# Will this change to a Trainium2 kernel pass its check?

The kernel runs 3 model parts in a row (dcn, ernie, nllbd) on the 8 cores of one Trainium2 chip. It is written with Tile and Bass and kept as a source tree under src/, which a build step joins into one file. The check builds it, runs it in the instruction-level simulator with the race detector on, and compares the outputs with a reference. The source before the change passes.

## The change

~~~diff
--- a/src/common/exchange.py
+++ b/src/common/exchange.py
@@ -8,33 +8,45 @@
 DIE = 4
 MASKS = (0x000F, 0x00F0, 0x0F00, 0xF000)
 ARMS = 256
+LATEST = 6
 class Exchange:
     def __init__(self, k, cc):
-        self.k, self.cc, self.free = k, cc, list(cc.sems)
+        self.k, self.cc, self.free, self.reading = k, cc, list(cc.sems), []
+    def _semaphores(self):
+        self.settle(LATEST)
+        return self.free.pop(0), self.free.pop(0)
+    def settle(self, keep=0):
+        while len(self.reading) > keep:
+            sem, inc, src = self.reading.pop(0)
+            self.cc.wait_inc(sem, inc, acquire_for_writing=[src], block_collective=True)
     def _send(self, dst, src, **how):
-        sem = self.free.pop(0)
-        inc = self.cc.remote_dma_broadcast_einops(dst, src, remote_sem=sem, **how)
+        sem, read = self._semaphores()
+        inc = self.cc.remote_dma_broadcast_einops(dst, src, remote_sem=sem, local_sem=read, **how)
+        self.reading.append((read, self.k.nc.gpsimd.remote_dma_broadcast_local_sem_inc, src))
         self.cc.wait_inc(sem, inc, acquire=[dst])
     def gather(self, dst, src, pattern=GATHER, **sizes):
         self._send(dst, src, repeat=pattern, **({"sizes": sizes} if sizes else {}))
     def scatter(self, dst, src, pattern=SCATTER, **sizes):
         self._send(dst, src, rearrange=pattern, **({"sizes": sizes} if sizes else {}))
-    def _to_die(self, dst, part):
-        sem = self.free.pop(0)
+    def _to_die(self, dst, part, src):
+        sem, read = self._semaphores()
         for arm in self.k.tc.SwitchCoreId([mybir.EngineType.Pool], n=ARMS):
             me, transfers = arm.logical % DIE, []
             for mate in range(DIE):
                 peer = get_cc_xor_peer_info(arm.logical, me ^ mate, node_id_4=arm.node_id_4)
                 to = bass.Dst(dst[:, me, :], rid=peer.peer_routing_id, pnc=peer.peer_pid, write_sem=sem.sem)
                 transfers.append(bass.RemoteDMATransfer(dma_engine_mask=MASKS[mate], src=part(mate), dst=to))
-            self.cc.remote_dma_fused(transfers)
-        self.cc.wait_inc(sem, 16, acquire=[dst])
+            self.cc.remote_dma_fused(transfers, local_sem=read)
+        self.reading.append((read, 16, src[:]))
+        self.cc.wait_inc(sem, 16, acquire=[dst[:]])
     def die_scatter(self, dst, src):
-        self._to_die(dst, lambda mate: src[:, mate, :])
+        self._to_die(dst, lambda mate: src[:, mate, :], src)
     def die_gather(self, dst, src):
-        self._to_die(dst, lambda mate: src)
+        self._to_die(dst, lambda mate: src[:], src)
 @contextmanager
 def opened(k, transfers, outs, dies_only=False):
-    with k.tc.collective(replica_groups=GROUP, sems=transfers, shared_outs=outs, alternate_barrier_sems=dies_only) as cc:
-        yield Exchange(k, cc)
+    with k.tc.collective(replica_groups=GROUP, sems=2 * transfers, shared_outs=outs, alternate_barrier_sems=dies_only) as cc:
+        ex = Exchange(k, cc)
+        yield ex
+        ex.settle()
 
--- a/src/dcn/cross.py
+++ b/src/dcn/cross.py
@@ -10,7 +10,7 @@
         acc = k.arena.bank("acc", [P, 512], F32)
         accumulate(k, acc[:], [(w[:, c, P * q : P * (q + 1)], x[:, c, :]) for c in range(8)])
         out = by_owner(z[:, :, P * q : P * (q + 1)])
-        k.nc.scalar.activation(out, split(acc[:]), ACT.Identity, bias=bias[:, q : q + 1])
+        mark(k, "z", k.nc.scalar.activation(out, split(acc[:]), ACT.Identity, bias=bias[:, q : q + 1]))
     ex.die_scatter(k.arena["dcn.z_all"], z)
 def begin(k):
     z, x0, x1 = k.arena["dcn.z_all"][:].rearrange("p r (q t) -> p (r q) t", q=2), k.arena["dcn.x"], k.arena["dcn.x1"]
--- a/src/dcn/plan.py
+++ b/src/dcn/plan.py
@@ -4,23 +4,23 @@
 COLUMNS = [("dcn_b_c0", 2), ("dcn_b_d1", 4), ("dcn_b_d2", 8)]
 ROWS = [[("dcn_b_c1", 0)], [("dcn_b_c2", 0)], [("dcn_b_d3", 0)], [("dcn_b_n", 0)], [("dcn_g_n", 0)]]
 LOADS = [
-    Load("dcn.w_c0", "dcn_w_c0", (P, 8, 256), "dcn.x", "dcn.deep1"),
+    Load("dcn.w_c0", "dcn_w_c0", (P, 8, 256), "start", "dcn.deep1"),
     Load("dcn.w_d1", "dcn_w_d1", (P, 8, 512), "dcn.x", "dcn.deep1", parts=2),
     Load("dcn.w_d2", "dcn_w_d2", (P, 4, 1024), "dcn.x", "dcn.deep2"),
     Load("dcn.w_c1", "dcn_w_c1", (P, 8, 1024), "dcn.x", "dcn.cross1", parts=2),
-    Load("dcn.w_c2", "dcn_w_c2", (P, 8, 1024), "dcn.x", "dcn.out", parts=2),
-    Load("dcn.w_d3", "dcn_w_d3", (P, 8, 1024), "dcn.x", "dcn.out", parts=2),
+    Load("dcn.w_c2", "dcn_w_c2", (P, 8, 1024), "dcn.deep1", "dcn.out", parts=2, after="z"),
+    Load("dcn.w_d3", "dcn_w_d3", (P, 8, 1024), "dcn.deep1", "dcn.out", parts=2),
 ]
 BUFFERS = [b for load in LOADS for b in load.buffers()] + [
     Buf("dcn.x", (P, 1024), "start", "dcn.out"),
     Buf("dcn.xT", (P, 8, P), "start", "dcn.cross1"),
-    Buf("dcn.z", (P, 4, 256), "dcn.deep1", "dcn.cross1"),
+    Buf("dcn.z", (P, 4, 256), "dcn.deep1", "dcn.out"),
     Buf("dcn.z_all", (P, 4, 256), "start", "dcn.cross1"),
     *(Buf(f"dcn.x_die{b}", (P, 1024), "start", "dcn.x") for b in range(4)),
     Buf("dcn.xT_die", (P, 8, 512), "dcn.x", "dcn.deep1"),
     Buf("dcn.h1T", (P, 4, 512), "dcn.deep1", "dcn.deep2"),
-    Buf("dcn.part0", (P, 4, 512), "dcn.deep2", "dcn.cross1"),
-    Buf("dcn.part1", (P, 4, 512), "dcn.deep2", "dcn.cross1"),
+    Buf("dcn.part0", (P, 4, 512), "dcn.deep2", "dcn.out"),
+    Buf("dcn.part1", (P, 4, 512), "dcn.deep2", "dcn.out"),
     Buf("dcn.part_all0", (P, 4, 512), "start", "dcn.out"),
     Buf("dcn.part_all1", (P, 4, 512), "start", "dcn.out"),
     Buf("dcn.h2T", (P, 8, P), "dcn.out", "dcn.out"),
--- a/src/dcn/x.py
+++ b/src/dcn/x.py
@@ -1,9 +1,10 @@
 import concourse.bass as bass
 from src.common.evac import copy
+from src.common.exchange import DIE
 from src.common.matmul import turn_chunks
 from src.common.shapes import P
 def load_die(k):
-    die = k.nc.sync.partition_id() // 4
+    die = k.nc.sync.partition_id() // DIE
     for g in range(8):
         dst = k.arena[f"dcn.x_die{g // 2}"][64 * (g % 2) : 64 * (g % 2 + 1), :]
         k.nc.sync.dma_start(out=dst, in_=k.ins["dcn_x"][bass.ds(die * 64 + P * g, 64), :])
--- a/src/ernie/plan.py
+++ b/src/ernie/plan.py
@@ -13,6 +13,7 @@
     Load("ernie.w_up", "ernie_w_up", (P, 8, 384), "dcn.cross1", "ernie.ffn2", after="c1"),
     Load("ernie.w_down", "ernie_w_down", (P, 3, 1024), "dcn.cross1", "ernie.ffn2", after="c1"),
 ]
+LAST = "ernie.out2"
 WOVEN = ("nllbd.memory", "ernie.attn0", "ernie.attn1")
 BUFFERS = [b for load in LOADS for b in load.buffers()] + [
     Buf("ernie.angles", (P, 2, 6, 64), "start", "dcn.deep2"),
@@ -30,15 +31,15 @@
         Buf(f"ernie.mix{b}", (P, 2, 256), f"ernie.attn{b}", f"ernie.attn{b}"),
         *(Buf(f"ernie.probs{b}{h}", (P, 256 * b + 256), f"ernie.attn{b}", f"ernie.attn{b}") for h in range(2)),
         *(Buf(f"ernie.probsT{b}{l}", (P, 2 * b + 2, 2, P), f"ernie.attn{b}", f"ernie.attn{b}") for l in range(2)),
-        Buf(f"ernie.in{b}", (P, 256), "dcn.hand", f"ernie.attn{b}"),
+        Buf(f"ernie.in{b}", (P, 256), "dcn.hand", LAST),
         Buf(f"ernie.in_all{b}", (P, 8, 256), "dcn.hand", f"ernie.attn{b}"),
-        Buf(f"ernie.o_send{b}", (P, 8, 256), f"ernie.attn{b}", f"ernie.mid{b}"),
+        Buf(f"ernie.o_send{b}", (P, 8, 256), f"ernie.attn{b}", LAST),
         Buf(f"ernie.o_all{b}", (P, 8, 256), "dcn.hand", f"ernie.mid{b}"),
         Buf(f"ernie.mid{b}", (P, 256), f"ernie.mid{b}", f"ernie.out{b}", F32),
-        Buf(f"ernie.h{b}", (P, 256), f"ernie.mid{b}", f"ernie.ffn{b}"),
+        Buf(f"ernie.h{b}", (P, 256), f"ernie.mid{b}", LAST),
         Buf(f"ernie.h_all{b}", (P, 8, 256), "dcn.hand", f"ernie.ffn{b}"),
-        Buf(f"ernie.d_send{b}", (P, 8, 256), f"ernie.ffn{b}", f"ernie.out{b}"),
+        Buf(f"ernie.d_send{b}", (P, 8, 256), f"ernie.ffn{b}", LAST),
         Buf(f"ernie.d_all{b}", (P, 8, 256), "dcn.hand", f"ernie.out{b}"),
-        Buf(f"ernie.y{b}", (32, 1024), f"ernie.out{b}", f"ernie.out{b}"),
+        Buf(f"ernie.y{b}", (32, 1024), f"ernie.out{b}", LAST),
     ]
 
--- a/src/schedule.py
+++ b/src/schedule.py
@@ -18,6 +18,7 @@
 ]
 def _start(k):
     k.nc.scalar.preload_act_table_set("natural_log_exp_and_others")
+    k.stream.advance("start")
     dcn_x.load_die(k)
     k.vec.load(k.nc.scalar)
     rope.load(k)
@@ -30,6 +31,7 @@
         dcn_x.turn_die(k)
         k.vec.turn()
         cross.first(k, ex)
+        at("dcn.deep1")
         deep.first(k)
         dcn_x.turn_own(k)
         deep.second(k, ex)
@@ -51,7 +53,8 @@
     at("dcn.hand")
     with opened(k, len(_received(k)), _received(k)) as ex:
         hand.send(k, ex, ss)
-        hand.gather(k, ex, 1)
+        for j in range(3):
+            hand.gather(k, ex, j)
         at("nllbd.memory")
         run(qkv.block(k, 0))
         at("ernie.attn0")
@@ -67,19 +70,17 @@
         _second_block(k, ex, w)
         _third_block(k, ex, w)
         w.add(n=nllbd.layer(k, ex, at))
-        w.play("ama mam aqaqa oooO")
+        w.play("am am am aq aq A O")
         at("ernie.attn1")
-        w.play("qqQ bmbM b xb X bB ttT")
-        hand.gather(k, ex, 0)
-        w.play("fff r")
+        w.play("q Q b m b M x b X b B T")
+        k.late.turn()
+        hand.gather(k, ex, 3)
+        w.play("f")
         at("ernie.ffn0")
-        w.play("fffF rrrR yY")
-        k.late.turn()
+        w.play("ff r fffF rr R y Y")
         w.play("pP")
-        hand.gather(k, ex, 2)
         at("ernie.out0")
-        w.play("cc n gc n c n g n c n C n gg uu n uU gG n z n Z n vvv n s n S n vv n v V n h n H nnN")
-        hand.gather(k, ex, 3)
+        w.play("cc n g n c n n c n c n gg C n uu U g n g n n g n n G n Z n s S n vv n v n v n vv V n h H N")
         w.finish()
 def _second_block(k, ex, w):
     w.add(
~~~

## Review

The diff adds at("dcn.deep1") in src/schedule.py, moves hand.gather and k.late.turn, and changes the play strings. This look opens the first 80 lines of the schedule before the change. In which order do the stages, exchanges and play letters stand, and how many transfers does each exchange open?

~~~text
$ cat -n src/schedule.py | sed -n '1,80p'
1	from src.common import consts
2	from src.common.exchange import opened
3	from src.common.fibers import Weave, run
4	from src.common.shapes import BF16
5	from src.dcn import cross, deep, hand
6	from src.dcn import out as dcn_out
7	from src.dcn import x as dcn_x
8	from src.ernie import attention, attn_out, ffn, mid, qkv, rope
9	from src.ernie import out as ernie_out
10	from src.ernie.config import BLOCKS
11	from src.nllbd import flow as nllbd
12	from src.nllbd import memory
13	ORDER = [
14	    ("start", "dcn.x"), ("dcn.deep1",), ("dcn.deep2",), ("dcn.cross1",), ("dcn.out",), ("dcn.hand",), ("nllbd.memory",), ("ernie.attn0",),
15	    ("ernie.attn1", "ernie.mid0"), ("ernie.attn2", "ernie.ffn0", "ernie.mid1"),
16	    ("ernie.out0", "ernie.ffn1", "ernie.mid2", "ernie.out1", "ernie.ffn2", "ernie.out2", "nllbd.self", "nllbd.self_out",
17	     "nllbd.cross", "nllbd.cross_out", "nllbd.ffn", "nllbd.out"),
18	]
19	def _start(k):
20	    k.nc.scalar.preload_act_table_set("natural_log_exp_and_others")
21	    dcn_x.load_die(k)
22	    k.vec.load(k.nc.scalar)
23	    rope.load(k)
24	    k.stream.advance("dcn.x")
25	    consts.build(k)
26	    dcn_x.load_own(k)
27	def _dcn(k, at):
28	    received = [k.arena[f"dcn.{n}"][:] for n in ("z_all", "part_all0", "part_all1")]
29	    with opened(k, len(received), received, dies_only=True) as ex:
30	        dcn_x.turn_die(k)
31	        k.vec.turn()
32	        cross.first(k, ex)
33	        deep.first(k)
34	        dcn_x.turn_own(k)
35	        deep.second(k, ex)
36	        rope.tables(k)
37	        cross.begin(k)
38	        dcn_out.gain(k)
39	        run(cross.second(k))
40	        at("dcn.cross1")
41	        for half in range(2):
42	            deep.reduce(k, half)
43	        return dcn_out.output(k, cross.third(k))
44	def _received(k):
45	    names = ["nllbd.x"] + [f"nllbd.{n}_all" for n in ("mix", "o", "cmix", "co", "part", "sum")]
46	    names += [f"ernie.{n}_all{b}" for n in ("in", "o", "h", "d") for b in range(BLOCKS)]
47	    return [k.arena[n][:] for n in names] + [t[:, :] for t in (*k.y0_all, *k.y1_all)]
48	def _layers(k, at, ss):
49	    k.y0_all = [k.nc.dram_tensor(f"y0_all{j}", [256, 1024], BF16) for j in range(hand.PIECES)]
50	    k.y1_all = [k.nc.dram_tensor(f"y1_all{b}", [256, 1024], BF16) for b in range(BLOCKS)]
51	    at("dcn.hand")
52	    with opened(k, len(_received(k)), _received(k)) as ex:
53	        hand.send(k, ex, ss)
54	        hand.gather(k, ex, 1)
55	        at("nllbd.memory")
56	        run(qkv.block(k, 0))
57	        at("ernie.attn0")
58	        k.late.load(k.nc.sync)
59	        w = Weave(
60	            m=memory.keys_values(k),
61	            a=attention.block(k, 0),
62	            o=attn_out.block(k, ex, 0),
63	            x=mid.block(k, ex, 0),
64	            f=ffn.block(k, ex, 0),
65	            p=ernie_out.block(k, ex, 0),
66	        )
67	        _second_block(k, ex, w)
68	        _third_block(k, ex, w)
69	        w.add(n=nllbd.layer(k, ex, at))
70	        w.play("ama mam aqaqa oooO")
71	        at("ernie.attn1")
72	        w.play("qqQ bmbM b xb X bB ttT")
73	        hand.gather(k, ex, 0)
74	        w.play("fff r")
75	        at("ernie.ffn0")
76	        w.play("fffF rrrR yY")
77	        k.late.turn()
78	        w.play("pP")
79	        hand.gather(k, ex, 2)
80	        at("ernie.out0")
~~~

The lines gave ORDER at 13-18, with "dcn.out" after "dcn.cross1", and the exchange for the layers opened at line 52; the rest past line 80 is missing. The stages decide where buffers lie, and the changed plans extend lifetimes to "dcn.out" and "ernie.out2". Where does the at function of the schedule advance, and how do the stages after line 80 and the second and third block join the weave?

~~~text
$ cat -n src/schedule.py | sed -n '80,150p'
80	        at("ernie.out0")
81	        w.play("cc n gc n c n g n c n C n gg uu n uU gG n z n Z n vvv n s n S n vv n v V n h n H nnN")
82	        hand.gather(k, ex, 3)
83	        w.finish()
84	def _second_block(k, ex, w):
85	    w.add(
86	        q=qkv.block(k, 1),
87	        b=attention.block(k, 1),
88	        t=attn_out.block(k, ex, 1),
89	        y=mid.block(k, ex, 1),
90	        g=ffn.block(k, ex, 1),
91	        s=ernie_out.block(k, ex, 1),
92	    )
93	def _third_block(k, ex, w):
94	    w.add(
95	        r=qkv.block(k, 2),
96	        c=attention.block(k, 2),
97	        u=attn_out.block(k, ex, 2),
98	        z=mid.block(k, ex, 2),
99	        v=ffn.block(k, ex, 2),
100	        h=ernie_out.block(k, ex, 2),
101	    )
102	def run_all(k):
103	    at = lambda stage: k.stream.advance(stage)
104	    with k.tc.manual_schedule():
105	        _start(k)
106	        _layers(k, at, _dcn(k, at))
~~~

ORDER at src/schedule.py lines 13-18 groups several stages together, and the diff gives Buf entries new last stages and some Load entries new first stages. This look opens the arena, reached from k.arena in line 28. How does it place a Buf in memory, does it treat grouped stages as overlapping, and how does it order a new tile after the old one on the same bytes?

~~~text
$ cat -n src/common/arena.py | sed -n '1,80p'
1	from dataclasses import dataclass
2	from src.common.shapes import BANK, BF16, nbytes
3	ARENA_BYTES = 176 * 1024
4	RESTS = (4, 3, 2, 1, 0)
5	RINGS = {
6	    "acc": (0, 1, 2, 3),
7	    "rows": (4, 5, 0, 1),
8	    "score": (0, 1, 2, 3),
9	    "wide": (0, 2),
10	    "dense": (4, 5),
11	    "tp": (6, 7),
12	    "aux": (6, 7),
13	}
14	@dataclass(frozen=True)
15	class Buf:
16	    name: str
17	    shape: tuple
18	    first: str
19	    last: str
20	    dtype: object = BF16
21	    @property
22	    def size(self):
23	        return -(-nbytes(self.shape, self.dtype) // 32) * 32
24	def _slack(placed, lo, hi, first, last):
25	    slack = 99
26	    for o, size, f, l in placed:
27	        if o < hi and lo < o + size:
28	            gap = max(first - l, f - last)
29	            if gap <= 0:
30	                return None
31	            slack = min(slack, gap)
32	    return slack
33	def _place(bufs, at, limit, rest):
34	    placed, out = [], {}
35	    for b in bufs:
36	        first, last = at[b.first], at[b.last]
37	        assert first <= last, b
38	        spots = []
39	        for o in sorted({0} | {o + size for o, size, _, _ in placed}):
40	            slack = _slack(placed, o, o + b.size, first, last)
41	            if slack is not None:
42	                spots.append((o + b.size > limit, -min(slack, rest), o))
43	        out[b.name] = min(spots)[2]
44	        placed.append((out[b.name], b.size, first, last))
45	    return out, max(bufs, key=lambda b: out[b.name] + b.size)
46	def solve(bufs, order, limit=ARENA_BYTES, rounds=60):
47	    at = {s: i for i, stages in enumerate(order) for s in stages}
48	    for rest in RESTS:
49	        todo = sorted(bufs, key=lambda b: (-b.size, at[b.first], b.name))
50	        for _ in range(rounds):
51	            out, top = _place(todo, at, limit, rest)
52	            if out[top.name] + top.size <= limit:
53	                return out
54	            todo.remove(top)
55	            todo.insert(0, top)
56	    raise AssertionError(f"the arena is too small: {top.name} ends at {out[top.name] + top.size}")
57	class Arena:
58	    def __init__(self, sbuf, psum, bufs, order):
59	        self.sbuf, self.psum = sbuf, psum
60	        self.bufs = {b.name: b for b in bufs}
61	        self.offsets = solve(bufs, order)
62	        self.tiles, self.turn = {}, {}
63	    def __getitem__(self, name):
64	        if name not in self.tiles:
65	            b = self.bufs[name]
66	            self.tiles[name] = self.sbuf.tile(list(b.shape), b.dtype, offset=self.offsets[name], name=name.replace(".", "_"))
67	        return self.tiles[name]
68	    def bank(self, ring, shape, dtype):
69	        i = self.turn[ring] = self.turn.get(ring, -1) + 1
70	        starts = RINGS[ring]
71	        return self.psum.tile(list(shape), dtype, offset=starts[i % len(starts)] * BANK, name=f"{ring}{i}")
~~~

Line 103 shows that at is k.stream.advance. In src/common/arena.py, _slack refuses a shared byte unless the stage indices differ by at least 1, and solve lays out from the sizes and the ORDER indices; "start" and "dcn.x" both have index 0. Lines 66-67 make a tile at its first use and leave the later overwrite order to the library. Where are advance, Load, mark and the after field defined and used?

~~~text
$ grep -rnE 'def advance|class |mark\(|after=|LAST|\.stream|ORDER|\.late|def fire|local_sem|settle|partition_id' src
src/main.py:4:from src.common.stream import Stream
src/main.py:12:from src.schedule import ORDER, run_all
src/main.py:20:    last = ORDER[-1][-1]
src/main.py:28:        k = Kernel(tc, ins, outs, Arena(sbuf, psum, bufs, ORDER), work)
src/main.py:30:        k.late = Vectors(k, "late", nllbd_plan.COLUMNS, nllbd_plan.ROWS)
src/main.py:31:        k.stream = Stream(k, LOADS)
src/ernie/plan.py:3:from src.common.stream import Load
src/ernie/plan.py:8:    Load("ernie.w_q", "ernie_w_q", (P, 8, 256), "dcn.cross1", "ernie.attn2", after="c1"),
src/ernie/plan.py:9:    Load("ernie.w_k", "ernie_w_k", (P, 8, P), "dcn.cross1", "ernie.attn2", after="c1"),
src/ernie/plan.py:10:    Load("ernie.w_v", "ernie_w_v", (P, 8, P), "dcn.cross1", "ernie.attn2", after="c1"),
src/ernie/plan.py:11:    Load("ernie.w_o", "ernie_w_o", (P, 2, 1024), "dcn.cross1", "ernie.attn2", after="c1"),
src/ernie/plan.py:12:    Load("ernie.w_gate", "ernie_w_gate", (P, 8, 384), "dcn.cross1", "ernie.ffn2", after="c1"),
src/ernie/plan.py:13:    Load("ernie.w_up", "ernie_w_up", (P, 8, 384), "dcn.cross1", "ernie.ffn2", after="c1"),
src/ernie/plan.py:14:    Load("ernie.w_down", "ernie_w_down", (P, 3, 1024), "dcn.cross1", "ernie.ffn2", after="c1"),
src/ernie/ffn.py:25:    mark(k, f"ffn{b}", k.last)
src/ernie/qkv.py:17:        mark(k, f"qkv{b}", inst)
src/nllbd/norm.py:10:    gain, bias = k.late.column(f"nllbd_g_{which}"), k.late.column(f"nllbd_b_{which}")
src/nllbd/norm.py:21:    w, b = k.weight(weight), k.late.column(bias)
src/nllbd/plan.py:3:from src.common.stream import Load
src/nllbd/plan.py:14:    Load("nllbd.w_q", "nllbd_w_q", (P, 8, P), "ernie.attn0", "nllbd.self", after="qkv0"),
src/nllbd/plan.py:15:    Load("nllbd.w_k", "nllbd_w_k", (P, 8, P), "ernie.attn0", "nllbd.self", after="qkv0"),
src/nllbd/plan.py:16:    Load("nllbd.w_v", "nllbd_w_v", (P, 8, P), "ernie.attn0", "nllbd.self", after="qkv0"),
src/nllbd/plan.py:17:    Load("nllbd.w_o", "nllbd_w_o", (P, 8, P), "ernie.attn0", "nllbd.self_out", after="qkv0"),
src/nllbd/plan.py:18:    Load("nllbd.w_cq", "nllbd_w_cq", (P, 8, P), "ernie.attn0", "nllbd.cross", after="qkv0"),
src/nllbd/plan.py:19:    Load("nllbd.w_co", "nllbd_w_co", (P, 8, P), "ernie.attn0", "nllbd.cross_out", after="qkv0"),
src/nllbd/plan.py:20:    Load("nllbd.w_up", "nllbd_w_up", (P, 8, 512), "ernie.ffn0", "nllbd.ffn", after="ffn0"),
src/nllbd/plan.py:21:    Load("nllbd.w_down", "nllbd_w_down", (P, 4, 1024), "ernie.ffn0", "nllbd.ffn", after="ffn0"),
src/nllbd/self_attn.py:16:    nc.scalar.activation(kT[:], acc[:], ACT.Identity, bias=k.late.column("nllbd_b_k"))
src/nllbd/self_attn.py:18:    pairs = [(s[:, :ROWS], r) for s, r in k.late.row_term(["nllbd_b_v"], 0, P)]
src/nllbd/ffn.py:8:    wu, wd, bias = k.weight("nllbd.w_up"), k.weight("nllbd.w_down"), k.late.column("nllbd_b_up")
src/nllbd/attn_out.py:7:    pairs = [(s[:, :ROWS], r) for s, r in k.late.row_term([f"nllbd_b_{name}"], 0, P)]
src/nllbd/out.py:7:    pairs = [(s[:, :ROWS], r) for s, r in k.late.row_term(["nllbd_b_down"], 0, P)]
src/schedule.py:13:ORDER = [
src/schedule.py:24:    k.stream.advance("dcn.x")
src/schedule.py:58:        k.late.load(k.nc.sync)
src/schedule.py:77:        k.late.turn()
src/schedule.py:103:    at = lambda stage: k.stream.advance(stage)
src/dcn/cross.py:26:        mark(k, "c1", nc.vector.tensor_mul(t[:], acc[:], x0[:, at]))
src/dcn/x.py:6:    die = k.nc.sync.partition_id() // 4
src/dcn/x.py:11:    own, x = k.nc.gpsimd.partition_id(), k.arena["dcn.x"]
(55 lines in all)
~~~

The grep pointed to src/common/stream.py through src/main.py line 4, and listed loads after "z" (in the diff), "c1", "qkv0" and "ffn0"; src/ernie/ffn.py line 25 makes ffn0, and the diff puts at("ernie.ffn0") after one f step. The listing printed no definition of the stream. How does advance pick the loads, and which queue and wait do they get?

~~~text
$ cat -n src/common/stream.py | sed -n '1,75p'
1	from dataclasses import dataclass
2	from src.common.arena import Buf
3	from src.common.order import wait_for
4	RING = 16
5	@dataclass(frozen=True)
6	class Load:
7	    name: str
8	    source: str
9	    shape: tuple
10	    at: str
11	    last: str
12	    parts: int = 1
13	    after: str = ""
14	    first: int = 0
15	    def buffers(self):
16	        p, chunks, width = self.shape
17	        return [Buf(f"{self.name}.{i}", (p, chunks // self.parts, width), self.at, self.last) for i in range(self.parts)]
18	class Weight:
19	    def __init__(self, k, load):
20	        self.tiles = [k.arena[b.name] for b in load.buffers()]
21	        self.step = load.shape[1] // load.parts
22	    def __getitem__(self, at):
23	        rows, c, columns = at
24	        return self.tiles[c // self.step][rows, c % self.step, columns]
25	class Stream:
26	    def __init__(self, k, loads):
27	        self.k, self.loads, self.count = k, {x.name: x for x in loads}, 0
28	        self.ring = [k.tc.alloc_semaphore(f"stream{i}") for i in range(RING)]
29	    def weight(self, name):
30	        return Weight(self.k, self.loads[name])
31	    def advance(self, stage):
32	        for load in self.loads.values():
33	            if load.at == stage:
34	                self._issue(load)
35	    def _issue(self, load):
36	        k = self.k
37	        src = k.ins[load.source].rearrange("(c p) n -> p c n", p=load.shape[0])
38	        step = load.shape[1] // load.parts
39	        for i, buf in enumerate(load.buffers()):
40	            dst, sem = k.arena[buf.name], self.ring[self.count % RING]
41	            self.count += 1
42	            with k.tc.tile_critical(name=f"load_{self.count}", done={(sem, 16): [dst[:]]}) as section:
43	                k.nc.sync.dma_start(out=dst[:], in_=src[:, load.first + step * i : load.first + step * (i + 1), :]).then_inc(sem, 16)
44	            if load.after:
45	                wait_for(k, section, load.after)
~~~

Lines 31-45 show advance selecting loads whose at equals the stage, all on nc.sync, with a ring of 16 semaphores reused in order and an optional wait_for a mark. Loads keep their relative order when w_c0 moves to "start". The same diff makes sources stay live until settle. Which tiles does src/dcn/hand.py send, and how many transfers stand there?

~~~text
$ cat -n src/dcn/hand.py | sed -n '1,60p'
1	from src.common.matmul import turn_chunks
2	from src.common.norms import inverse_root
3	from src.common.shapes import ALU, F32, P
4	from src.common.store import store_rows
5	from src.ernie.config import BLOCKS, EPS
6	PIECES = 4
7	def send(k, ex, ss):
8	    nc, y, scale = k.nc, k.arena["dcn.y"], k.tmp([P, 1], F32, "rstd")
9	    inverse_root(k, scale[:], ss[:, :1], 1.0 / 1024, EPS)
10	    hn = k.arena["dcn.normed"]
11	    nc.vector.tensor_scalar(out=hn[:], in0=y[:], scalar1=scale[:], scalar2=None, op0=ALU.mult)
12	    ps = turn_chunks(k, hn, P, 8)
13	    gain = k.vec.column("ernie_g_a").unsqueeze(2).to_broadcast([P, 8, 32])
14	    for b in range(BLOCKS):
15	        at = slice(32 * (b + 1), 32 * (b + 2))
16	        h = k.arena[f"ernie.in{b}"]
17	        nc.vector.tensor_mul(h[:].rearrange("p (c t) -> p c t", c=8), ps[:, :, at], gain)
18	        ex.gather(k.arena[f"ernie.in_all{b}"][:], h[:])
19	    ps = turn_chunks(k, y, P, 8)
20	    nc.scalar.copy(k.arena["ernie.x"][:], ps[:])
21	def gather(k, ex, j):
22	    ex.gather(k.y0_all[j][:, :], k.arena["dcn.y"][32 * j : 32 * (j + 1), :], "R q f -> S (R q) f")
23	    store_rows(k, k.outs[0], k.y0_all[j], j)
~~~

src/dcn/hand.py shows three sends from ernie.in0 to in2 at lines 14-18 and gather(j) sending 32 rows of dcn.y at line 22, so dcn.y must outlive the settle of each piece. The exchange of the diff sends from other nllbd tiles too. Which first and last stage does each Buf have, so that sources can be held against the settle point?

~~~text
$ grep -rnE 'Buf\(|Load\(|\.(gather|scatter|die_gather|die_scatter)\(|alloc_semaphore|_FIRST|_LAST' src/nllbd
src/nllbd/cross_attn.py:13:    ex.gather(k.arena["nllbd.cmix_all"][:], k.arena["nllbd.cmix"][:])
src/nllbd/plan.py:11:    Load("nllbd.mem", "nllbd_mem", (P, 3, 1024), "dcn.cross1", "ernie.attn0"),
src/nllbd/plan.py:12:    Load("nllbd.w_ck", "nllbd_w_ck", (P, 8, P), "dcn.cross1", "ernie.attn1"),
src/nllbd/plan.py:13:    Load("nllbd.w_cv", "nllbd_w_cv", (P, 8, P), "dcn.cross1", "ernie.attn1"),
src/nllbd/plan.py:14:    Load("nllbd.w_q", "nllbd_w_q", (P, 8, P), "ernie.attn0", "nllbd.self", after="qkv0"),
src/nllbd/plan.py:15:    Load("nllbd.w_k", "nllbd_w_k", (P, 8, P), "ernie.attn0", "nllbd.self", after="qkv0"),
src/nllbd/plan.py:16:    Load("nllbd.w_v", "nllbd_w_v", (P, 8, P), "ernie.attn0", "nllbd.self", after="qkv0"),
src/nllbd/plan.py:17:    Load("nllbd.w_o", "nllbd_w_o", (P, 8, P), "ernie.attn0", "nllbd.self_out", after="qkv0"),
src/nllbd/plan.py:18:    Load("nllbd.w_cq", "nllbd_w_cq", (P, 8, P), "ernie.attn0", "nllbd.cross", after="qkv0"),
src/nllbd/plan.py:19:    Load("nllbd.w_co", "nllbd_w_co", (P, 8, P), "ernie.attn0", "nllbd.cross_out", after="qkv0"),
src/nllbd/plan.py:20:    Load("nllbd.w_up", "nllbd_w_up", (P, 8, 512), "ernie.ffn0", "nllbd.ffn", after="ffn0"),
src/nllbd/plan.py:21:    Load("nllbd.w_down", "nllbd_w_down", (P, 4, 1024), "ernie.ffn0", "nllbd.ffn", after="ffn0"),
src/nllbd/plan.py:24:    Buf("nllbd.memT", (P, 8, MEMORY), "nllbd.memory", "ernie.attn1"),
src/nllbd/plan.py:25:    Buf("nllbd.kcT", (P, MEMORY), "nllbd.memory", "nllbd.cross"),
src/nllbd/plan.py:26:    Buf("nllbd.vc", (P, 3, P), "nllbd.memory", "nllbd.cross"),
src/nllbd/plan.py:27:    Buf("nllbd.x", (P, 1024), "dcn.hand", "nllbd.self_out"),
src/nllbd/plan.py:28:    Buf("nllbd.q", (P, 2, N), "nllbd.memory", "nllbd.cross"),
src/nllbd/plan.py:29:    Buf("nllbd.mix", (P, N), "nllbd.self", "nllbd.self_out"),
src/nllbd/plan.py:30:    Buf("nllbd.mix_all", (P, 8, N), "dcn.hand", "nllbd.self_out"),
src/nllbd/plan.py:31:    Buf("nllbd.o", (N, P), "nllbd.self_out", "nllbd.self_out"),
src/nllbd/plan.py:32:    Buf("nllbd.o_all", (N, 8, P), "dcn.hand", "nllbd.self_out"),
src/nllbd/plan.py:33:    Buf("nllbd.x1", (N, 1024), "nllbd.self_out", "nllbd.cross_out", F32),
src/nllbd/plan.py:34:    Buf("nllbd.cmix", (P, N), "nllbd.cross", "nllbd.cross_out"),
src/nllbd/plan.py:35:    Buf("nllbd.cmix_all", (P, 8, N), "dcn.hand", "nllbd.cross_out"),
src/nllbd/plan.py:36:    Buf("nllbd.co", (N, P), "nllbd.cross_out", "nllbd.cross_out"),
src/nllbd/plan.py:37:    Buf("nllbd.co_all", (N, 8, P), "dcn.hand", "nllbd.cross_out"),
src/nllbd/plan.py:38:    Buf("nllbd.x2", (N, 1024), "nllbd.cross_out", "nllbd.out", F32),
src/nllbd/plan.py:39:    Buf("nllbd.part", (N, 8, P), "nllbd.ffn", "nllbd.out"),
src/nllbd/plan.py:40:    Buf("nllbd.part_all", (N, 8, P), "dcn.hand", "nllbd.out"),
src/nllbd/plan.py:41:    Buf("nllbd.sum", (N, P), "nllbd.out", "nllbd.out", F32),
src/nllbd/plan.py:42:    Buf("nllbd.sum_all", (N, 8, P), "dcn.hand", "nllbd.out", F32),
src/nllbd/plan.py:43:    Buf("nllbd.y", (N, 1024), "nllbd.out", "nllbd.out"),
src/nllbd/self_attn.py:24:    ex.gather(k.arena["nllbd.mix_all"][:], k.arena["nllbd.mix"][:])
src/nllbd/ffn.py:25:    ex.scatter(k.arena["nllbd.part_all"][:], out[:])
src/nllbd/attn_out.py:10:    ex.gather(y_all[:], y[:])
src/nllbd/out.py:11:    ex.gather(k.arena["nllbd.sum_all"][:], total[:])
~~~

The nllbd sources mix, o, cmix, co, part and sum all have first and last stages in the final group of ORDER, so no later group can lie on them. No Buf of the vectors is in that listing, and the diff moves k.late.turn before at("ernie.ffn0"). What stages do the vector tiles get in src/main.py, which line 30 of it named, and how is the weight list built?

~~~text
$ cat -n src/main.py | sed -n '1,60p'
1	from src.common import consts
2	from src.common.arena import ARENA_BYTES, Arena
3	from src.common.kernel import Kernel
4	from src.common.stream import Stream
5	from src.common.vectors import Vectors
6	from src.dcn import config as dcn_config
7	from src.dcn import plan as dcn_plan
8	from src.ernie import config as ernie_config
9	from src.ernie import plan as ernie_plan
10	from src.nllbd import config as nllbd_config
11	from src.nllbd import plan as nllbd_plan
12	from src.schedule import ORDER, run_all
13	def input_shard_spec():
14	    return dcn_config.SHARDS | ernie_config.SHARDS | nllbd_config.SHARDS
15	EARLY_COLUMNS = dcn_plan.COLUMNS + ernie_plan.COLUMNS + nllbd_plan.EARLY_COLUMNS
16	EARLY_ROWS = dcn_plan.ROWS + nllbd_plan.EARLY_ROWS
17	LOADS = dcn_plan.LOADS + ernie_plan.LOADS + nllbd_plan.LOADS
18	BUFFERS = dcn_plan.BUFFERS + ernie_plan.BUFFERS + nllbd_plan.BUFFERS
19	def tile_stack_dcn_ernie_nllbd_kernel(tc, ins, outs):
20	    last = ORDER[-1][-1]
21	    bufs = BUFFERS + consts.buffers(last)
22	    bufs += Vectors.buffers("early", "start", "dcn.x", last) + Vectors.buffers("late", "ernie.attn0", "ernie.attn1", last)
23	    with (
24	        tc.sbuf_pool(name="arena", bufs=1) as sbuf,
25	        tc.sbuf_pool(name="work", bufs=2) as work,
26	        tc.psum_pool(name="banks", bufs=1) as psum,
27	    ):
28	        k = Kernel(tc, ins, outs, Arena(sbuf, psum, bufs, ORDER), work)
29	        k.vec = Vectors(k, "early", EARLY_COLUMNS, EARLY_ROWS)
30	        k.late = Vectors(k, "late", nllbd_plan.COLUMNS, nllbd_plan.ROWS)
31	        k.stream = Stream(k, LOADS)
32	        run_all(k)
~~~

Line 22 gives the late vectors the names attn0, attn1 and last; their exact meaning was not shown, though the new turn stands at ernie.attn1. Another hazard is letter c (attention block 2), played after p and interleaved with n, while attn2 has index 9 and out0 index 10. Which tiles do the ernie weights and buffers hold over attn2, and which are first at index 10?

~~~text
$ cat -n src/ernie/plan.py | sed -n '6,45p'
6	ROWS = []
7	LOADS = [
8	    Load("ernie.w_q", "ernie_w_q", (P, 8, 256), "dcn.cross1", "ernie.attn2", after="c1"),
9	    Load("ernie.w_k", "ernie_w_k", (P, 8, P), "dcn.cross1", "ernie.attn2", after="c1"),
10	    Load("ernie.w_v", "ernie_w_v", (P, 8, P), "dcn.cross1", "ernie.attn2", after="c1"),
11	    Load("ernie.w_o", "ernie_w_o", (P, 2, 1024), "dcn.cross1", "ernie.attn2", after="c1"),
12	    Load("ernie.w_gate", "ernie_w_gate", (P, 8, 384), "dcn.cross1", "ernie.ffn2", after="c1"),
13	    Load("ernie.w_up", "ernie_w_up", (P, 8, 384), "dcn.cross1", "ernie.ffn2", after="c1"),
14	    Load("ernie.w_down", "ernie_w_down", (P, 3, 1024), "dcn.cross1", "ernie.ffn2", after="c1"),
15	]
16	WOVEN = ("nllbd.memory", "ernie.attn0", "ernie.attn1")
17	BUFFERS = [b for load in LOADS for b in load.buffers()] + [
18	    Buf("ernie.angles", (P, 2, 6, 64), "start", "dcn.deep2"),
19	    *(Buf(f"ernie.angles{i}", (P, 6, 64, 2), "dcn.deep2", "dcn.deep2") for i in range(2)),
20	    Buf("ernie.cos", (P, TOKENS), "dcn.deep2", "ernie.attn2"),
21	    Buf("ernie.sin", (P, TOKENS), "dcn.deep2", "ernie.attn2"),
22	    Buf("ernie.x", (P, 8, P), "dcn.hand", "ernie.mid2"),
23	    Buf("ernie.kT", (P, TOKENS), "ernie.attn0", "ernie.attn2"),
24	    Buf("ernie.v", (P, 6, P), "ernie.attn0", "ernie.attn2"),
25	]
26	for b in range(BLOCKS):
27	    BUFFERS += [
28	        Buf(f"ernie.raw{b}", (P, 4, 256), WOVEN[b], f"ernie.attn{b}"),
29	        Buf(f"ernie.q{b}", (P, 2, 256), WOVEN[b], f"ernie.attn{b}"),
30	        Buf(f"ernie.mix{b}", (P, 2, 256), f"ernie.attn{b}", f"ernie.attn{b}"),
31	        *(Buf(f"ernie.probs{b}{h}", (P, 256 * b + 256), f"ernie.attn{b}", f"ernie.attn{b}") for h in range(2)),
32	        *(Buf(f"ernie.probsT{b}{l}", (P, 2 * b + 2, 2, P), f"ernie.attn{b}", f"ernie.attn{b}") for l in range(2)),
33	        Buf(f"ernie.in{b}", (P, 256), "dcn.hand", f"ernie.attn{b}"),
34	        Buf(f"ernie.in_all{b}", (P, 8, 256), "dcn.hand", f"ernie.attn{b}"),
35	        Buf(f"ernie.o_send{b}", (P, 8, 256), f"ernie.attn{b}", f"ernie.mid{b}"),
36	        Buf(f"ernie.o_all{b}", (P, 8, 256), "dcn.hand", f"ernie.mid{b}"),
37	        Buf(f"ernie.mid{b}", (P, 256), f"ernie.mid{b}", f"ernie.out{b}", F32),
38	        Buf(f"ernie.h{b}", (P, 256), f"ernie.mid{b}", f"ernie.ffn{b}"),
39	        Buf(f"ernie.h_all{b}", (P, 8, 256), "dcn.hand", f"ernie.ffn{b}"),
40	        Buf(f"ernie.d_send{b}", (P, 8, 256), f"ernie.ffn{b}", f"ernie.out{b}"),
41	        Buf(f"ernie.d_all{b}", (P, 8, 256), "dcn.hand", f"ernie.out{b}"),
42	        Buf(f"ernie.y{b}", (32, 1024), f"ernie.out{b}", f"ernie.out{b}"),
43	    ]
~~~

Line 42 gives ernie.y0 first stage out0 (index 10), while lines 28-32 end raw2, q2, mix2, probs2 and probsT2 at attn2 (index 9). _slack may thus give them one spot, yet the diff plays "pP" before the c letters, and the settle of y0 comes later still. When does src/ernie/out.py first write ernie.y0, and which send and wait does p make?

~~~text
$ cat -n src/ernie/out.py | sed -n '1,30p'
1	from src.common.matmul import accumulate
2	from src.common.shapes import BF16, F32, P
3	def block(k, ex, b):
4	    nc, parts, mid, rows = k.nc, k.arena[f"ernie.d_all{b}"], k.arena[f"ernie.mid{b}"], k.arena[f"ernie.y{b}"]
5	    acc = k.arena.bank("aux", [P, 256], F32)
6	    accumulate(k, acc[:], [(k.arena["ident"][:], parts[:, r, :]) for r in range(8)])
7	    yT = k.tmp([P, 8, 2, 16], BF16, "yT")
8	    for odd in range(2):
9	        pick = lambda ap: ap.rearrange("p (c t two) -> p c t two", c=8, two=2)[:, :, :, odd]
10	        nc.vector.tensor_add(yT[:, :, odd, :], pick(acc[:]), pick(mid[:]))
11	    yield
12	    ps = k.arena.bank("tp", [32, 8, P], BF16)
13	    for c in range(8):
14	        nc.tensor.transpose(ps[:, c, :], yT[:, c].rearrange("p o t -> p (o t)"), k.arena["ident"][:])
15	    nc.scalar.copy(rows[:], ps[:].rearrange("q c f -> q (c f)"))
16	    if b == 0:
17	        ex.gather(k.arena["nllbd.x"][:], rows[16:32, :], "R (l i) f -> S (l R i) f", l=2, i=8)
18	    ex.gather(k.y1_all[b][:, :], rows[:], "R q f -> S (R q) f")
19	    _store(k, b)
20	def _store(k, b):
21	    dst = k.outs[1][256 * b : 256 * (b + 1), :].rearrange("(l r i odd) f -> odd l r i f", l=2, r=8, odd=2)
22	    src = k.y1_all[b][:, :].rearrange("(r odd l i) f -> odd l r i f", r=8, odd=2, l=2)
23	    for odd in range(2):
24	        for l in range(2):
25	            k.nc.sync.dma_start(out=dst[odd, l], in_=src[odd, l])
~~~

Line 4 creates ernie.y0 at the first p step, lines 15-18 fill and send it, and its wait on the read side now stands six sends later. Whether attn2 tiles share its bytes depends on _place in src/common/arena.py and all sizes. Which remaining sizes and stages, in dcn, consts, vectors and the N, MEMORY and TOKENS constants, enter that layout?

~~~text
$ grep -rnE 'Buf\("dcn|Buf\("[^den]|Buf\(f"(dcn|\{)|Buf\([a-z]|def buffers|^ *(N|MEMORY|TOKENS|BLOCKS|ROWS|[A-Z_]*COLUMNS|[A-Z_]*ROWS)(, [A-Z]+)* =|^ +\("nllbd_|^ +\("ernie_' src
src/main.py:15:EARLY_COLUMNS = dcn_plan.COLUMNS + ernie_plan.COLUMNS + nllbd_plan.EARLY_COLUMNS
src/main.py:16:EARLY_ROWS = dcn_plan.ROWS + nllbd_plan.EARLY_ROWS
src/ernie/config.py:2:BLOCKS = 3
src/ernie/config.py:4:TOKENS = BLOCKS * BLOCK
src/ernie/plan.py:5:COLUMNS = [("ernie_g_a", 8), ("ernie_g_m", 8)]
src/ernie/plan.py:6:ROWS = []
src/ernie/plan.py:19:    *(Buf(f"ernie.angles{i}", (P, 6, 64, 2), "dcn.deep2", "dcn.deep2") for i in range(2)),
src/ernie/plan.py:28:        Buf(f"ernie.raw{b}", (P, 4, 256), WOVEN[b], f"ernie.attn{b}"),
src/ernie/plan.py:29:        Buf(f"ernie.q{b}", (P, 2, 256), WOVEN[b], f"ernie.attn{b}"),
src/ernie/plan.py:30:        Buf(f"ernie.mix{b}", (P, 2, 256), f"ernie.attn{b}", f"ernie.attn{b}"),
src/ernie/plan.py:31:        *(Buf(f"ernie.probs{b}{h}", (P, 256 * b + 256), f"ernie.attn{b}", f"ernie.attn{b}") for h in range(2)),
src/ernie/plan.py:32:        *(Buf(f"ernie.probsT{b}{l}", (P, 2 * b + 2, 2, P), f"ernie.attn{b}", f"ernie.attn{b}") for l in range(2)),
src/ernie/plan.py:33:        Buf(f"ernie.in{b}", (P, 256), "dcn.hand", f"ernie.attn{b}"),
src/ernie/plan.py:34:        Buf(f"ernie.in_all{b}", (P, 8, 256), "dcn.hand", f"ernie.attn{b}"),
src/ernie/plan.py:35:        Buf(f"ernie.o_send{b}", (P, 8, 256), f"ernie.attn{b}", f"ernie.mid{b}"),
src/ernie/plan.py:36:        Buf(f"ernie.o_all{b}", (P, 8, 256), "dcn.hand", f"ernie.mid{b}"),
src/ernie/plan.py:37:        Buf(f"ernie.mid{b}", (P, 256), f"ernie.mid{b}", f"ernie.out{b}", F32),
src/ernie/plan.py:38:        Buf(f"ernie.h{b}", (P, 256), f"ernie.mid{b}", f"ernie.ffn{b}"),
src/ernie/plan.py:39:        Buf(f"ernie.h_all{b}", (P, 8, 256), "dcn.hand", f"ernie.ffn{b}"),
src/ernie/plan.py:40:        Buf(f"ernie.d_send{b}", (P, 8, 256), f"ernie.ffn{b}", f"ernie.out{b}"),
src/ernie/plan.py:41:        Buf(f"ernie.d_all{b}", (P, 8, 256), "dcn.hand", f"ernie.out{b}"),
src/ernie/plan.py:42:        Buf(f"ernie.y{b}", (32, 1024), f"ernie.out{b}", f"ernie.out{b}"),
src/nllbd/config.py:1:ROWS = 96
src/nllbd/config.py:2:MEMORY = 384
src/nllbd/plan.py:5:COLUMNS = [(f"nllbd_{v}_{n}", 8) for n in "acm" for v in "gb"]
src/nllbd/plan.py:7:ROWS = [[(f"nllbd_b_{n}", P * i) for i, n in enumerate(("v", "o", "co", "down"))]]
src/nllbd/plan.py:8:EARLY_COLUMNS = [("nllbd_b_ck", 1)]
src/nllbd/plan.py:9:EARLY_ROWS = [[("nllbd_b_cv", 0)]]
src/dcn/plan.py:4:COLUMNS = [("dcn_b_c0", 2), ("dcn_b_d1", 4), ("dcn_b_d2", 8)]
src/dcn/plan.py:5:ROWS = [[("dcn_b_c1", 0)], [("dcn_b_c2", 0)], [("dcn_b_d3", 0)], [("dcn_b_n", 0)], [("dcn_g_n", 0)]]
src/dcn/plan.py:15:    Buf("dcn.x", (P, 1024), "start", "dcn.out"),
src/dcn/plan.py:16:    Buf("dcn.xT", (P, 8, P), "start", "dcn.cross1"),
src/dcn/plan.py:17:    Buf("dcn.z", (P, 4, 256), "dcn.deep1", "dcn.cross1"),
src/dcn/plan.py:18:    Buf("dcn.z_all", (P, 4, 256), "start", "dcn.cross1"),
src/dcn/plan.py:19:    *(Buf(f"dcn.x_die{b}", (P, 1024), "start", "dcn.x") for b in range(4)),
src/dcn/plan.py:20:    Buf("dcn.xT_die", (P, 8, 512), "dcn.x", "dcn.deep1"),
src/dcn/plan.py:21:    Buf("dcn.h1T", (P, 4, 512), "dcn.deep1", "dcn.deep2"),
src/dcn/plan.py:22:    Buf("dcn.part0", (P, 4, 512), "dcn.deep2", "dcn.cross1"),
src/dcn/plan.py:23:    Buf("dcn.part1", (P, 4, 512), "dcn.deep2", "dcn.cross1"),
src/dcn/plan.py:24:    Buf("dcn.part_all0", (P, 4, 512), "start", "dcn.out"),
(71 lines in all)
~~~

The listing gave most sizes (y0 is 2048 bytes, probs2 and probsT2 are 1536 and 3072), but stopped before the dcn end and the vectors, so the layout cannot be worked out fully. The other side of the hazard is block 2 of attention, letter c. When does it first create probs, probsT, mix and o_send, before or after its yields?

~~~text
$ cat -n src/ernie/attention.py | sed -n '1,70p'
1	from src.common.evac import copy
2	from src.common.matmul import accumulate
3	from src.common.shapes import F32, P
4	from src.common.softmax import exponentials, scaled_identity
5	from src.ernie.config import HEADS, SCALE
6	def _scores(k, q, l, tile):
7	    n, kT = P * (tile + 1), k.arena["ernie.kT"]
8	    s = k.arena.bank("wide", [P, 1024], F32) if n > 512 else k.arena.bank("score", [P, 512], F32)
9	    for lo in range(0, n, 512):
10	        hi = min(n, lo + 512)
11	        k.nc.tensor.matmul(s[:, lo:hi], q[:, P * l : P * (l + 1)], kT[:, lo:hi], start=True, stop=hi < n)
12	        if hi == n:
13	            k.nc.tensor.matmul(s[:, n - P : n], k.arena["ident"][:], k.arena["mask"][:], start=False, stop=True)
14	    return s[:, :n]
15	def _turned(k, out, probs, total, tile, head):
16	    diag = scaled_identity(k, total, P)
17	    for r0 in range(0, tile + 1, 4):
18	        n = min(4, tile + 1 - r0)
19	        ps = k.arena.bank("tp", [P, n, P], F32)
20	        for r in range(n):
21	            accumulate(k, ps[:, r, :], [(probs[:, P * (r0 + r) : P * (r0 + r + 1)], diag[:])])
22	        copy(k, out[:, r0 : r0 + n, head, :], ps[:])
23	def block(k, b):
24	    q, v, mixT = k.arena[f"ernie.q{b}"], k.arena["ernie.v"], k.arena[f"ernie.mix{b}"]
25	    turned = [k.arena[f"ernie.probsT{b}{l}"] for l in range(2)]
26	    def start(l):
27	        out = []
28	        for head in range(HEADS):
29	            s = _scores(k, q[:, head, :], l, 2 * b + l)
30	            probs = k.arena[f"ernie.probs{b}{head}"]
31	            out.append((probs, exponentials(k, probs[:, : s.shape[1]], s, P, SCALE)))
32	        return out
33	    def turn(l, heads):
34	        for head, (probs, total) in enumerate(heads):
35	            _turned(k, turned[l], probs, total, 2 * b + l, head)
36	    def mix(l):
37	        acc = k.arena.bank("aux", [P, HEADS, P], F32)
38	        accumulate(k, acc[:], [(v[:, r, :], turned[l][:, r]) for r in range(2 * b + l + 1)])
39	        copy(k, mixT[:, :, P * l : P * (l + 1)], acc[:])
40	    first = start(0)
41	    yield
42	    turn(0, first)
43	    yield
44	    second = start(1)
45	    yield
46	    mix(0)
47	    yield
48	    turn(1, second)
49	    yield
50	    mix(1)
~~~

The answer is before the first yield: src/ernie/attention.py lines 24-31 fetch mix2, both probsT2 tiles and then the probs2 tiles in the first c step; o_send is not in those lines. The layout is not fully computed, as the vectors, consts and the dcn end stayed unread. Does the changed kernel stop on a cycle between the slot of ernie.y0 and an attn2 tile?

## Verdict

1. The change gives sends a second semaphore and delays the read-side wait on the source until more than six are pending, or to the end. It extends source lifetimes, replays the weave, and loads dcn.w_c0 earlier and dcn.w_c2 and dcn.w_d3 later.
2. Loads: src/common/stream.py lines 31-45 keep their ring order. The diff marks "z" in cross.first before at("dcn.deep1"). Closed for order; mark and wait_for were not read.
3. nllbd sources first and last stand in the last group (src/nllbd/plan.py 29-41), so stages give them no later overlay. dcn.y, the late vectors, the semaphore limit and the collective's library code remain open.
4. Heaviest risk: src/common/arena.py 24-32 lets a tile ending at index 9 share bytes with one starting at 10. ernie.y0 starts at ernie.out0 (10), but "pP" fills and sends it (src/ernie/out.py 4-18) before any c step. The first c step creates mix2, probsT2 and probs2 (src/ernie/attention.py 24-31), all of index 9.
5. Before, no explicit read-side wait on y0 was left to come, so such a share likely did no harm. Now settle names y0 again only after later sends. The c tile would wait for y0's release, and that settle likely stands behind sends that need attention.
6. Whether these tiles share bytes was not computed in full, so the hazard is open. With extended lifetimes crowding the arena, a share is likely, and it ends as a cycle of waits.

Forecast: deadlock.

## The check

~~~text
tile_stack_dcn_ernie_nllbd.py: 45 modules, 1247 lines
E   concourse.bass_interp.DeadlockException: Deadlock detected!
E   Tile ernie_probs20_2230 (needed by I-2235, InstActivation from src/common/softmax.py:7) is waiting for a slot of tag 'offset=61408 bytes=1536 bufs=1 align_bytes=32' of pool 'arena' (bufs=1); live tiles on the bytes of that tag's free slots: ernie_y0_2190.
E   If tiles on the same bytes must be live at the same time, give one of them other bytes, for example with offset= or a larger ring window.
Core 0 deadlocked waiting for tile slot ernie_probs20_2230 (space=SB, bytes=196608, tag=Some("offset=61408 bytes=1536 bufs=1 align_bytes=32_arena_95")) in I-2235
(cores stuck: [0]; every core's waits and its program are in check.log)
1 failed
~~~

## Finding the cause

The build stopped: probs20 waits for a slot at byte 61408 on which ernie.y0 is still live. The cure may also concern other tiles of the last ORDER group made before attention block 2 ends, such as ernie.d_send1 of letter g. At which of its steps does src/ernie/ffn.py create d_send and send it?

~~~text
$ cat -n src/ernie/ffn.py | sed -n '1,50p'
1	from src.common.evac import copy
2	from src.common.matmul import accumulate
3	from src.common.order import mark
4	from src.common.shapes import ACT, ALU, BF16, F32, P
5	LOWEST = -44.0
6	def _silu(k, gate):
7	    nc, n = k.nc, gate.shape[1]
8	    g, e, out = (k.tmp([P, n], t, name) for t, name in ((F32, f"gate{n}"), (F32, f"exp{n}"), (BF16, f"silu{n}")))
9	    k.last = nc.vector.tensor_scalar(out=g[:], in0=gate, scalar1=LOWEST, scalar2=None, op0=ALU.max)
10	    nc.scalar.activation(e[:], g[:], ACT.Exp, scale=-1.0)
11	    nc.scalar.activation(e[:], e[:], ACT.Ln, bias=1.0)
12	    nc.scalar.activation(e[:], e[:], ACT.Exp, scale=-1.0)
13	    nc.vector.tensor_mul(out[:], g[:], e[:])
14	    return out
15	def block(k, ex, b):
16	    h, send = k.arena[f"ernie.h_all{b}"], k.arena[f"ernie.d_send{b}"]
17	    wg, wu, wd = (k.weight(f"ernie.w_{n}") for n in ("gate", "up", "down"))
18	    hid = [k.tmp([P, 256], BF16, f"hidden{j}") for j in range(3)]
19	    def products(*parts):
20	        acc = k.arena.bank("dense", [P, 2, 8, 32], F32)
21	        for i, (w, j) in enumerate(parts):
22	            accumulate(k, acc[:, i], [(w[:, c, P * j : P * (j + 1)], h[:, :, 32 * c : 32 * (c + 1)]) for c in range(8)])
23	        return acc[:].rearrange("p i s t -> p (i s t)")
24	    s01 = _silu(k, products((wg, 0), (wg, 1)))
25	    mark(k, f"ffn{b}", k.last)
26	    yield
27	    acc = products((wg, 2), (wu, 0))
28	    s2 = _silu(k, acc[:, :256])
29	    k.nc.vector.tensor_mul(hid[0][:], acc[:, 256:], s01[:, :256])
30	    yield
31	    acc = products((wu, 1), (wu, 2))
32	    k.nc.vector.tensor_mul(hid[1][:], acc[:, :256], s01[:, 256:])
33	    k.nc.vector.tensor_mul(hid[2][:], acc[:, 256:], s2[:])
34	    yield
35	    out = send[:].rearrange("p s (m t) -> p m s t", m=8)
36	    for m in range(0, 8, 2):
37	        acc = k.arena.bank("dense", [P, 2, 8, 32], F32)
38	        for j in range(2):
39	            flat = acc[:, j].rearrange("p s t -> p (s t)")
40	            accumulate(k, flat, [(wd[:, i, P * (m + j) : P * (m + j + 1)], hid[i][:]) for i in range(3)])
41	        copy(k, out[:, m : m + 2], acc[:])
42	        if m < 6:
43	            yield
44	    ex.scatter(k.arena[f"ernie.d_all{b}"][:], send[:])
~~~

The lines show that d_send1 is fetched at the first g step, which stands after the first c step, and is sent at the end of letter g. The one tile the message names as holding the slot is ernie.y0. Does the build order all slots once the layout knows that letter p runs while the attn2 tiles are still needed?

The message says that ernie_probs20 waits for its slot at byte 61408 while ernie_y0 is live there. In src/schedule.py "ernie.out0" opens the last ORDER group (index 10) and attn2 stands at 9, so _slack in src/common/arena.py lets y0 and probs20 share bytes. But w.play("pP") writes and sends y0 before the first c step, where src/ernie/attention.py line 30 creates probs20. The changed Exchange keeps y0 in self.reading until more than six sends are pending, and names it again in settle at acquire_for_writing. That settle follows probs20 in program order, so probs20 waits for a release that likely stands behind sends needing attention's result. The delayed wait in src/common/exchange.py likely set it off; the ORDER entry for out0 no longer fits.

~~~diff
--- a/src/schedule.py
+++ b/src/schedule.py
@@ -12,8 +12,8 @@
 from src.nllbd import memory
 ORDER = [
     ("start", "dcn.x"), ("dcn.deep1",), ("dcn.deep2",), ("dcn.cross1",), ("dcn.out",), ("dcn.hand",), ("nllbd.memory",), ("ernie.attn0",),
-    ("ernie.attn1", "ernie.mid0"), ("ernie.attn2", "ernie.ffn0", "ernie.mid1"),
-    ("ernie.out0", "ernie.ffn1", "ernie.mid2", "ernie.out1", "ernie.ffn2", "ernie.out2", "nllbd.self", "nllbd.self_out",
+    ("ernie.attn1", "ernie.mid0"), ("ernie.attn2", "ernie.ffn0", "ernie.mid1", "ernie.out0"),
+    ("ernie.ffn1", "ernie.mid2", "ernie.out1", "ernie.ffn2", "ernie.out2", "nllbd.self", "nllbd.self_out",
      "nllbd.cross", "nllbd.cross_out", "nllbd.ffn", "nllbd.out"),
 ]
 def _start(k):
~~~

With out0 at index 9, y0 cannot share bytes with any attn2 tile, so the named cycle should be gone and the arena likely still fits. The check likely passes; a second share, of another tile made before attention block 2 ends, is the main doubt.

~~~text
tile_stack_dcn_ernie_nllbd.py: 45 modules, 1247 lines
E   concourse.bass_interp.DeadlockException: Deadlock detected!
E   Tile total_94_2389 (needed by I-2392, InstActivation from src/common/softmax.py:7) is waiting for a slot of tag 'total' of pool 'work' (bufs=2); all of that tag's slots are held by total_86_2335, total_88_2344.
E   If the tiles on a line above must be live at the same time, raise bufs= for their tag or give some of them another tag.
Core 0 deadlocked waiting for tile slot total_94_2389 (space=SB, bytes=4096, tag=Some("total_work_98")) in I-2392
(cores stuck: [0]; every core's waits and its program are in check.log)
1 failed
~~~

The slot cycle on y0 is gone; a second one names tag total of pool work, bufs=2, held by total_86 and total_88 while src/common/softmax.py line 7 asks for another. Attention block 2 makes totals in start and frees them in turn, with n letters between start(1) and turn(1). At which step does the nllbd self attention of letter n ask for its own totals?

~~~text
$ cat -n src/nllbd/self_attn.py | sed -n '1,50p'
1	from src.common.evac import copy
2	from src.common.matmul import accumulate
3	from src.common.shapes import ACT, BF16, F32, P
4	from src.nllbd import norm
5	from src.nllbd.attend import attend
6	from src.nllbd.config import ROWS
7	def mix(k, ex):
8	    nc, wk, wv = k.nc, k.weight("nllbd.w_k"), k.weight("nllbd.w_v")
9	    hT = k.tmp([P, 8, ROWS], BF16, "turned")
10	    yield from norm.turned(k, hT, k.arena["nllbd.x"][:ROWS, :], "a")
11	    yield
12	    norm.queries(k, hT, "nllbd.w_q", "nllbd_b_q")
13	    acc = k.arena.bank("aux", [P, ROWS], F32)
14	    accumulate(k, acc[:], [(wk[:, c, :], hT[:, c, :]) for c in range(8)])
15	    kT = k.tmp([P, ROWS], BF16, "keys")
16	    nc.scalar.activation(kT[:], acc[:], ACT.Identity, bias=k.late.column("nllbd_b_k"))
17	    acc = k.arena.bank("aux", [ROWS, P], F32)
18	    pairs = [(s[:, :ROWS], r) for s, r in k.late.row_term(["nllbd_b_v"], 0, P)]
19	    accumulate(k, acc[:], pairs + [(hT[:, c, :], wv[:, c, :]) for c in range(8)])
20	    v = k.tmp([ROWS, P], BF16, "values")
21	    copy(k, v[:], acc[:])
22	    yield
23	    yield from attend(k, k.arena["nllbd.mix"], kT[:], [v[:]], ROWS, causal=True)
24	    ex.gather(k.arena["nllbd.mix_all"][:], k.arena["nllbd.mix"][:])
~~~

Whether attention's totals and those of letter n meet depends on the step counts. Which blocks does letter n chain in src/nllbd/flow.py, which line 11 of the schedule imports, and in what order of yields?

~~~text
$ cat -n src/nllbd/flow.py | sed -n '1,60p'
1	from src.nllbd import attn_out, cross_attn, ffn, out, self_attn
2	def layer(k, ex, at):
3	    at("nllbd.self")
4	    yield from self_attn.mix(k, ex)
5	    yield
6	    at("nllbd.self_out")
7	    yield from attn_out.add(k, ex, "o", "nllbd.mix_all", "nllbd.x", "nllbd.x1")
8	    at("nllbd.cross")
9	    yield from cross_attn.mix(k, ex)
10	    yield
11	    at("nllbd.cross_out")
12	    yield from attn_out.add(k, ex, "co", "nllbd.cmix_all", "nllbd.x1", "nllbd.x2")
13	    at("nllbd.ffn")
14	    yield from ffn.partial(k, ex)
15	    yield
16	    at("nllbd.out")
17	    yield from out.output(k, ex)
~~~

The message names src/common/softmax.py line 7. Where is the total tile made, how is its tag formed, and what else in this file shares it?

~~~text
$ cat -n src/common/softmax.py | sed -n '1,40p'
1	from src.common.shapes import ACT, ALU, AXIS_X, BF16, F32, P
2	def exponentials(k, out, scores, rows, scale):
3	    nc = k.nc
4	    shift, total = k.tmp([rows, 1], F32, "shift"), k.tmp([rows, 1], F32, "total")
5	    nc.vector.reduce_max(out=shift[:], in_=scores, axis=AXIS_X)
6	    nc.vector.tensor_scalar(out=shift[:], in0=shift[:], scalar1=-scale, scalar2=None, op0=ALU.mult)
7	    nc.scalar.activation(out, scores, ACT.Exp, bias=shift[:], scale=scale, accum_out=total[:])
8	    return total
9	def scaled_identity(k, total, rows):
10	    inverse, diag = k.tmp([rows, 1], F32, "inverse"), k.tmp([rows, rows], BF16, "diag")
11	    k.nc.vector.reciprocal(inverse[:], total[:])
12	    k.nc.vector.tensor_scalar(out=diag[:], in0=k.arena["ident"][:rows, :rows], scalar1=inverse[:], scalar2=None, op0=ALU.mult)
13	    return diag
~~~

src/common/softmax.py line 4 makes total for each caller from one tag, and line 11 frees it in scaled_identity. src/nllbd/self_attn.py line 23 reaches attend after norm.turned and two yields; flow.py chains the parts. At which yields does attend hold its totals, and how many?

~~~text
$ cat -n src/nllbd/attend.py | sed -n '1,50p'
1	from src.common.evac import copy
2	from src.common.matmul import accumulate
3	from src.common.shapes import BF16, F32, P
4	from src.common.softmax import exponentials, scaled_identity
5	from src.nllbd.config import HEADS, ROWS, SCALE
6	def attend(k, out, kT, values, tile, causal):
7	    q, n = k.arena["nllbd.q"], kT.shape[1]
8	    tiles = len(values)
9	    probsT = k.tmp([tile, tiles, HEADS, ROWS], BF16, f"probsT{tiles}")
10	    heads = []
11	    for h in range(HEADS):
12	        s = k.arena.bank("score", [ROWS, n], F32)
13	        terms = [(q[:, h, :], kT)]
14	        if causal:
15	            terms.append((k.arena["ident"][:, :ROWS], k.arena["mask"][:, :ROWS]))
16	        accumulate(k, s[:], terms)
17	        probs = k.tmp([ROWS, n], BF16, f"probs{tiles}")
18	        heads.append((probs, exponentials(k, probs[:], s[:], ROWS, SCALE)))
19	    yield
20	    for h, (probs, total) in enumerate(heads):
21	        diag = scaled_identity(k, total, ROWS)
22	        ps = k.arena.bank("tp", [tile, tiles, ROWS], F32)
23	        for r in range(tiles):
24	            accumulate(k, ps[:, r, :], [(probs[:, tile * r : tile * (r + 1)], diag[:])])
25	        copy(k, probsT[:, :, h, :], ps[:])
26	    yield
27	    for h in range(HEADS):
28	        acc = k.arena.bank("aux", [P, ROWS], F32)
29	        accumulate(k, acc[:], [(values[r], probsT[:, r, h, :]) for r in range(tiles)])
30	        at = slice(64 * h, 64 * (h + 1))
31	        copy(k, out[at, :], acc[at, :])
~~~

attend makes two totals before its first yield (line 18) and frees them after it (line 21), so what attention does between those two steps of letter n matters. The step number depends on norm.turned. How many yields stand in src/nllbd/norm.py?

~~~text
$ cat -n src/nllbd/norm.py | sed -n '1,35p'
1	from src.common.matmul import accumulate, turn_chunks
2	from src.common.norms import layer_norm_rows
3	from src.common.shapes import ACT, ALU, BF16, F32, P
4	from src.nllbd.config import EPS, ROWS
5	def turned(k, hT, x, which):
6	    nc = k.nc
7	    xn = k.tmp([ROWS, 1024], BF16, "row16")
8	    layer_norm_rows(k, xn[:], x, ROWS, EPS)
9	    yield
10	    gain, bias = k.late.column(f"nllbd_g_{which}"), k.late.column(f"nllbd_b_{which}")
11	    for half in range(2):
12	        ps = turn_chunks(k, xn[:, 512 * half : 512 * (half + 1)], ROWS, 4)
13	        for i in range(4):
14	            c = 4 * half + i
15	            g, b = gain[:, c : c + 1], bias[:, c : c + 1]
16	            if half:
17	                nc.scalar.activation(hT[:, c, :], ps[:, i, :], ACT.Identity, bias=b, scale=g)
18	            else:
19	                nc.vector.tensor_scalar(out=hT[:, c, :], in0=ps[:, i, :], scalar1=g, scalar2=b, op0=ALU.mult, op1=ALU.add)
20	def queries(k, hT, weight, bias):
21	    w, b = k.weight(weight), k.late.column(bias)
22	    acc = k.arena.bank("aux", [P, ROWS], F32)
23	    accumulate(k, acc[:], [(w[:, c, :], hT[:, c, :]) for c in range(8)])
24	    both = acc[:].unsqueeze(1).to_broadcast([P, 2, ROWS])
25	    heads = k.arena["heads"][:].unsqueeze(2).to_broadcast([P, 2, ROWS])
26	    k.nc.vector.scalar_tensor_tensor(out=k.arena["nllbd.q"][:], in0=both, scalar=b, in1=heads, op0=ALU.add, op1=ALU.mult)
~~~

norm.turned has one yield, so by these lines letter n makes totals in its 4th step and frees them in its 5th, while c makes its second pair in its 3rd and frees it in its 5th. The play string of before seems to straddle too, so the meaning of play matters. How does Weave in src/common/fibers.py step letters, capitals and words?

~~~text
$ cat -n src/common/fibers.py | sed -n '1,50p'
1	class Weave:
2	    def __init__(self, **fibers):
3	        self.fibers, self.done = fibers, set()
4	    def add(self, **fibers):
5	        assert not self.fibers.keys() & fibers.keys()
6	        self.fibers.update(fibers)
7	    def play(self, pattern):
8	        for letter in pattern.replace(" ", ""):
9	            name = letter.lower()
10	            assert name not in self.done, f"fiber {name} is over"
11	            if letter.isupper():
12	                run(self.fibers[name])
13	                self.done.add(name)
14	            elif next(self.fibers[name], self) is self:
15	                self.done.add(name)
16	    def finish(self):
17	        for name in self.fibers.keys() - self.done:
18	            assert next(self.fibers[name], self) is self, f"fiber {name} has steps left"
19	def run(*fibers):
20	    for fiber in fibers:
21	        for _ in fiber:
22	            pass
~~~

src/common/fibers.py lines 7-15 step one letter at a time in the order written, with spaces ignored. The old string thus ran n4, c5, n5, and the changed one runs n4, c4, n5, c5. Does the build order all slots once n5 again stands behind c5, with the same number of n and c steps before the gg?

The message says that total_94 waits while total_86 and total_88 hold both slots of tag total. By src/ernie/attention.py, c3 runs start(1), which makes a pair, and c5 runs turn(1), whose reciprocal in scaled_identity frees it. By src/nllbd/attend.py, n4 makes another pair and n5 takes its reciprocals. The changed string in src/schedule.py, "cc n g n c n n c n c n gg C", runs c3 n3 n4 c4 n5 c5. The vector engine then has n5's reciprocal, which needs the totals of n4, ahead of c5's reciprocal, which would free their slots: a cycle. The string before ran n4, c5, n5, so no reciprocal of n5 stood ahead of c5's on the vector engine. The changed play string set this cycle off.

~~~diff
--- a/src/schedule.py
+++ b/src/schedule.py
@@ -80,7 +80,7 @@
         w.play("ff r fffF rr R y Y")
         w.play("pP")
         at("ernie.out0")
-        w.play("cc n g n c n n c n c n gg C n uu U g n g n n g n n G n Z n s S n vv n v n v n vv V n h H N")
+        w.play("cc n g n c n c n c n n gg C n uu U g n g n n g n n G n Z n s S n vv n v n v n vv V n h H N")
         w.finish()
 def _second_block(k, ex, w):
     w.add(
~~~

The order becomes c3 n3 c4 n4 c5 n5 n6, so the cycle on tag total should be gone. The check likely passes; another pair of steps in the changed string meeting on a work tag or on shared arena bytes is the main doubt.

~~~text
tile_stack_dcn_ernie_nllbd.py: 45 modules, 1247 lines
Relative error of output 0 in the simulator: 3.261e-03
Relative error of output 1 in the simulator: 4.745e-03
Relative error of output 2 in the simulator: 5.923e-03
1 passed
~~~

The fix was run again with one part left out at a time (lines of the changed kernel):
- src/schedule.py:15: needed; without it: E   concourse.bass_interp.DeadlockException: Deadlock detected!
- src/schedule.py:83: needed; without it: E   concourse.bass_interp.DeadlockException: Deadlock detected!

## Why

The changed kernel held two cycles of waits at the build. In the first, ernie_probs20 waited for bytes on which ernie_y0 was live: ORDER let out0 and attn2 share them, "pP" writes y0 before attention block 2 starts, and the new settle names y0 again later. In the second, total_94 (n4) waited for total_86 and total_88 (c3), which c5 reads last, and the changed play string put n5 ahead of c5. Leaving out either schedule edit brought a deadlock back; no run isolates settle, and the engine order behind the second cycle is inferred.

The first try slipped in curing y0 alone: the play string held another cycle.

In the source before the change and in the version that passed, c5 ran between n4 and n5; with n4, c4, n5, c5 the build deadlocked on tag total.

Read before the verdict: src/schedule.py:1-80, src/schedule.py:80-150, src/common/arena.py:1-80, src/common/stream.py:1-75, src/dcn/hand.py:1-60, src/main.py:1-60, src/ernie/plan.py:6-45, src/ernie/out.py:1-30, src/ernie/attention.py:1-70.
